# Will this change to a Trainium2 kernel pass its check?

The kernel runs 3 model parts in a row (pe, gru, lumina) on the 8 cores of one Trainium2 chip. It is written with Tile and Bass and kept as a source tree under src/, which a build step joins into one file. The check builds it, runs it in the instruction-level simulator with the race detector on, and compares the outputs with a reference. The source before the change passes.

## The change

~~~diff
--- a/src/common/banks.py
+++ b/src/common/banks.py
@@ -48,8 +48,8 @@
     ("rows1_early", (3,), "l_wo", "l_wo", ()),
     ("l_norm", (3, 4), "l_wo", "l_wo", ("rows1_early",)),
     ("down_late", (5,), "l_wo", "l_wo", ()),
-    ("shift2", (6,), "l_wo", "l_wo", ("part",)),
-    ("warm_wo2", (6,), "l_wo", "l_wo", ("part", "shift2")),
+    ("shift2", (6, 1), "l_wo", "l_wo", ("part",)),
+    ("warm_wo2", (2,), "l_wo", "l_wo", ("part",)),
     ("rows0_late", (7,), "l_wo", "l_wo", ("sum",)),
     ("gate", (0, 2, 3, 5), "l_ff", "l_ff", ()),
     ("gated", (1, 6, 4, 7), "l_ff", "l_ff", ()),
--- a/src/lumina/mlp.py
+++ b/src/lumina/mlp.py
@@ -3,19 +3,29 @@
 from src.lumina import mod, reduce
 from src.common.warm import warm
 from src.lumina.config import GATE_M, HC, INPUT_PARTS, KC, OWN, PARTS, TOKENS
-BANKS_GATE, BANKS_UP, BANKS_DOWN, BANKS_SUM, BANKS_ROWS, BANK_SHIFT = (banks.of(n) for n in ("gate", "gated", "part2", "sum2", "rows2", "shift2"))
+BANKS_GATE, BANKS_UP, BANKS_DOWN, BANKS_SUM, BANKS_ROWS, BANKS_SHIFT = (banks.of(n) for n in ("gate", "gated", "part2", "sum2", "rows2", "shift2"))
 AHEAD = 3
-def shift_columns(k, free):
-    nc, sb, ps = k.nc, k.sb, k.sb.bank(BANK_SHIFT)[:, 0 : 2 * HC]
+def shift_rows(k, free):
+    nc, sb, rows = k.nc, k.sb, []
     for pair in (*free, (k.dve, k.gains)):
         k.pe.after(*pair)
-    for i, (key, w) in enumerate((("l_gate", sb.l_w_gate), ("l_up", sb.l_w_up))):
-        for i_half in range(2):
-            k.stream.wait(k.pe, f"{key}{i_half}")
-        for j in range(HC):
-            for c in range(KC):
-                out = ps[:, HC * i + j : HC * i + j + 1]
-                inst = nc.tensor.matmul(out, lhsT=w[:, c, j * P : (j + 1) * P], rhs=sb.l_sh2[:, c : c + 1], start=(c == 0), stop=(c == KC - 1))
+    for i, (key, w, line, copy) in enumerate((("l_gate", sb.l_w_gate, k.act, nc.scalar.copy), ("l_up", sb.l_w_up, k.dve, nc.vector.tensor_copy))):
+        for part in range(2):
+            k.stream.wait(k.pe, f"{key}{part}")
+        ps = sb.bank(BANKS_SHIFT[i])
+        for c in range(KC):
+            j, lhs = c % 4, sb.l_sh2[:, c : c + 1].broadcast_to([P, 32])
+            inst = nc.tensor.matmul(ps[32 * j : 32 * j + 32], lhsT=lhs, rhs=w[:, c], start=c < 4, stop=c >= KC - 4, skip_group_check=True)
+        line.after(k.pe, k.pe.mark(inst))
+        rows.append((line, line.mark(copy(sb.l_srow[:, i], ps))))
+    return rows
+def shift_columns(k, rows):
+    nc, sb, ps = k.nc, k.sb, k.sb.bank(BANKS_SHIFT[0])[:, 0 : 2 * HC]
+    for pair in rows:
+        k.pe.after(*pair)
+    for n in range(2 * HC):
+        lhs = sb.l_srow[:, n // HC, n % HC * P : (n % HC + 1) * P]
+        inst = nc.tensor.matmul(ps[:, n : n + 1], lhsT=lhs, rhs=sb.k_32th[:, :], start=True, stop=True)
     k.dve.after(k.pe, k.pe.mark(inst))
     return k.dve.mark(nc.vector.tensor_copy(sb.l_bgu[:, :], ps))
 def hidden(k, shifted, past):
--- a/src/lumina/plan.py
+++ b/src/lumina/plan.py
@@ -62,6 +62,7 @@
     ("l_sh2", 1312, (P, 12), BF, "start", "end"),
     ("l_bgu", 1280, (P, 8), F32, "start", "end"),
     ("l_h2", V0 + 23296, (P, 12, 32), BF, "l_wo", "l_wo"),
+    ("l_srow", V0 + 24064, (P, 2, 512), BF, "l_wo", "l_wo"),
     ("l_hid", V0 + 24064, (P, 4, 256), BF, "l_ff", "l_down"),
     ("l_sg", V0 + 26112, (P, 2, 256), F32, "l_ff", "l_ff"),
     ("l_yt", V0 + 26112, (P, 12, 32), F32, "l_down", "end"),
--- a/src/schedule.py
+++ b/src/schedule.py
@@ -54,13 +54,14 @@
             early.keep()
             sixth.some(8)
             mark = early.rows()
-            shifted.append(mlp_of_lumina.shift_columns(k, free))
+            shifted.extend(mlp_of_lumina.shift_rows(k, free))
             k.pe.after(*mark)
             early_rows.append(mark)
         def send_rows(part, rows, *ready):
             k.x.to_first([y2[part].pieces(k, (0, rows, *ready))])
             y2[part].sent(k)
         x2 = lumina.middle(k, x, send_early, sixth.some)
+        shifts = mlp_of_lumina.shift_columns(k, shifted)
         mlp.output_chunk(k, y, 6, sixth.ps, sixth.mark)
         wide, narrow = mlp.late_rows(k, y, banks.of("rows0_late"))
         last_rows = (0, sb.pe_y0n[:, 0, 768:1024], (k.act, wide)), (8, sb.pe_y0n[0:32, 1, 768:1024], (k.act, narrow))
@@ -71,7 +72,7 @@
         tables.use(k, tables.SILU)
         y0.arrived(k, k.sp)
         k.x.arrived(k.sp, "h2b")
-        mlp_of_lumina.run(k, x2, shifted[0], (k.act, narrow), send_rows)
+        mlp_of_lumina.run(k, x2, shifts, (k.act, narrow), send_rows)
         k.x.departed(k.pool, k.x.so_far())
     y0.store(k, k.outs[0], slice(0, 768), (k.nc.sync,) * 2)
     with passage(k, "wide", (), (y1, y0_last)):
~~~

## Review

Nothing has been printed yet beyond the diff. The hunks in src/schedule.py put shift_rows where shift_columns stood and call shift_columns after lumina.middle. What surrounds send_early, what is in free, and which work stands between shift_rows, shift_columns and mlp_of_lumina.run?

~~~text
$ cat -n src/schedule.py | sed -n '1,80p'
1	from concourse import mybir
2	from src.common import banks, tables
3	from src.common.names import P
4	from src.common.results import Rows
5	from src.common.sections import passage
6	from src.common.warm import warm
7	from src.gru import layer as gru
8	from src.gru.output import rows as rows_of
9	from src.lumina import enter, fold, project
10	from src.lumina import layer as lumina
11	from src.lumina import mlp as mlp_of_lumina
12	from src.lumina.config import PARTS
13	from src.pe import layer as pe
14	from src.pe import mlp
15	def run(k):
16	    with k.tc.manual_schedule(engines={mybir.EngineType.SP}):
17	        stages(k)
18	def stages(k):
19	    sb = k.sb
20	    y0, y0_last, y1 = Rows(k, "y0", 10, 768), Rows(k, "y0_last", 10, 256), Rows(k, "y1", 6, 768)
21	    y2 = [Rows(k, f"y2{i}", 2, P * (chunks.stop - chunks.start)) for i, chunks in enumerate(PARTS)]
22	    with passage(k, "all", [row[0] for row in sb.rows], (y0,), (y1, y0_last, *y2)):
23	        y, entry, angles = pe.run(k)
24	        angles.spread(k)
25	        ones, folded, y0_rows = enter.blank(k), fold.Fold(k), mlp.RowsOf(k, y, banks.of("rows0"))
26	        weights = lumina.Late(k)
27	        g, late = gru.run(k, entry, weights.beside, folded, angles.make)
28	        x, free = enter.norm_and_send(k, g, late, lambda: y0_rows.turn(range(3)))
29	        weights.behind()
30	        folded.scale()
31	        folded.weights()
32	        last = rows_of(k, sb.l_xT[:, 0:6], (k.dve, x), banks.of("rows1_late"), sb.g_y1[:, 1], k.act)
33	        y0_rows.turn(range(3, 6))
34	        wide, narrow = y0_rows.copy(slice(0, 768))
35	        for line, mark in free:
36	            k.pe.after(line, mark)
37	        project.seed(k, folded, (0,))
38	        seventh = mlp.LateChunk(k, 7, banks.of("down_last"), [(k.act, last)])
39	        seventh.some(20)
40	        k.pe.after(k.act, narrow)
41	        project.seed(k, folded, (1,))
42	        blanked = enter.blank_rows(k)
43	        k.x.arrived(k.pool, "nall")
44	        wide_rows, narrow_rows = (0, sb.pe_y0n[:, 0, 0:768], (k.act, wide)), (8, sb.pe_y0n[0:32, 1, 0:768], (k.act, narrow))
45	        k.x.to_first([y0.pieces(k, wide_rows, narrow_rows), y1.pieces(k, (4, sb.g_y1[0:32, 1], (k.act, last)))])
46	        turns, v = project.run(k, folded, angles.mark, ones, seventh.some)
47	        early, shifted, early_rows = gru.Early(k, g), [], []
48	        k.pe.after(k.pool, blanked)
49	        mixed = lumina.weigh_heads(k, turns, v, early, lambda: mlp.output_chunk(k, y, 7, seventh.ps, seventh.mark))
50	        sixth = mlp.LateChunk(k, 6, banks.of("down_late"), [mixed[2]])
51	        def send_early():
52	            free = (k.act, k.act.n), (k.dve, k.dve.n)
53	            early.make()
54	            early.keep()
55	            sixth.some(8)
56	            mark = early.rows()
57	            shifted.append(mlp_of_lumina.shift_columns(k, free))
58	            k.pe.after(*mark)
59	            early_rows.append(mark)
60	        def send_rows(part, rows, *ready):
61	            k.x.to_first([y2[part].pieces(k, (0, rows, *ready))])
62	            y2[part].sent(k)
63	        x2 = lumina.middle(k, x, send_early, sixth.some)
64	        mlp.output_chunk(k, y, 6, sixth.ps, sixth.mark)
65	        wide, narrow = mlp.late_rows(k, y, banks.of("rows0_late"))
66	        last_rows = (0, sb.pe_y0n[:, 0, 768:1024], (k.act, wide)), (8, sb.pe_y0n[0:32, 1, 768:1024], (k.act, narrow))
67	        k.x.to_first([y0_last.pieces(k, *last_rows), y1.pieces(k, (0, sb.g_y1[0:64, 0], *early_rows))])
68	        for out in (y1, y0_last):
69	            out.sent(k)
70	        warm(k, banks.of("warm_wo2"), 10)
71	        tables.use(k, tables.SILU)
72	        y0.arrived(k, k.sp)
73	        k.x.arrived(k.sp, "h2b")
74	        mlp_of_lumina.run(k, x2, shifted[0], (k.act, narrow), send_rows)
75	        k.x.departed(k.pool, k.x.so_far())
76	    y0.store(k, k.outs[0], slice(0, 768), (k.nc.sync,) * 2)
77	    with passage(k, "wide", (), (y1, y0_last)):
78	        for out in (y1, y0_last):
79	            out.arrived(k, k.sp)
80	    y1.store(k, k.outs[1])
~~~

Lines 51-70 show shift_columns, whose place shift_rows takes, after early.rows has returned its mark and ahead of PE's wait for it, with free holding the ACT and DVE counts from before early.make, and sixth, late_rows and warm on banks in between. The diff edits src/common/banks.py: which tensors hold banks 6, 1 and 2 in l_wo, and what does the last tuple field mean?

~~~text
$ cat -n src/common/banks.py | sed -n '1,80p'
1	from src.common.stages import STAGES
2	ROWS = (
3	    ("tile", (0, 1), "start", "qkv", ()),
4	    ("q", (2,), "start", "qkv", ()),
5	    ("k", (3,), "start", "qkv", ()),
6	    ("pair", (4, 5), "start", "qkv", ()),
7	    ("v", (6,), "start", "qkv", ()),
8	    ("spare", (7,), "start", "qkv", ()),
9	    ("max", (0, 1, 2), "att", "att", ()),
10	    ("max_first", (1, 2, 3, 4), "att", "att", ("max",)),
11	    ("score", (3, 4, 5), "att", "att", ("max_first",)),
12	    ("out", (6, 7), "att", "att", ()),
13	    ("own", (1, 2), "att", "att", ("max", "max_first")),
14	    ("wo0", (0,), "att", "att", ("max",)),
15	    ("norm0", (1, 2), "att", "att", ("max", "max_first", "own")),
16	    ("wo1", (0,), "wo", "wo", ()),
17	    ("norm1", (1, 2), "wo", "wo", ()),
18	    ("up0", (3, 4, 0, 1), "wo", "up", ("wo1", "norm1")),
19	    ("wo2", (5,), "wo", "wo", ()),
20	    ("norm2", (6, 7), "wo", "wo", ()),
21	    ("up", (2, 5, 6, 7), "up", "up", ()),
22	    ("down", (0, 1, 2, 3), "down", "down", ()),
23	    ("rows0", (4, 7), "gru_out", "gru_out", ()),
24	    ("gate_rx", (0, 1), "gru", "gru", ()),
25	    ("gate_z", (2, 3), "gru", "gru", ()),
26	    ("gate_h", (4,), "gru", "gru", ()),
27	    ("state", (5, 6), "down", "gru", ()),
28	    ("warm_gru", (7,), "gru", "gru", ()),
29	    ("shift", (7, 3), "gru", "gru", ("gate_z", "warm_gru")),
30	    ("angles", (1,), "gru", "gru", ("gate_rx",)),
31	    ("late", (1, 3), "gru", "gru_out", ("gate_rx", "gate_z", "shift", "angles")),
32	    ("norm_x", (0, 2), "gru_out", "l_in", ()),
33	    ("rows1_late", (5,), "gru_out", "l_in", ()),
34	    ("down_last", (5,), "l_in", "l_qkv", ("rows1_late",)),
35	    ("warm_in", (3,), "l_in", "l_in", ()),
36	    ("pack", (0, 1, 2), "l_qkv", "l_qkv", ()),
37	    ("mean", (3, 4), "l_qkv", "l_qkv", ()),
38	    ("l_v", (6, 7), "l_qkv", "l_qkv", ()),
39	    ("l_score", (0, 1, 2), "l_att", "l_att", ()),
40	    ("l_max", (3, 4, 6), "l_att", "l_att", ()),
41	    ("l_out", (3, 4, 5), "l_att", "l_att", ("l_max",)),
42	    ("l_turn", (3, 4), "l_att", "l_att", ("l_max", "l_out")),
43	    ("l_row", (7, 2), "l_att", "l_att", ("l_score",)),
44	    ("warm_att", (7,), "l_att", "l_att", ("l_row",)),
45	    ("early", (7,), "l_att", "l_att", ("l_row", "warm_att")),
46	    ("part", (0, 1, 2, 6), "l_wo", "l_wo", ()),
47	    ("sum", (7, 0), "l_wo", "l_wo", ("part",)),
48	    ("rows1_early", (3,), "l_wo", "l_wo", ()),
49	    ("l_norm", (3, 4), "l_wo", "l_wo", ("rows1_early",)),
50	    ("down_late", (5,), "l_wo", "l_wo", ()),
51	    ("shift2", (6,), "l_wo", "l_wo", ("part",)),
52	    ("warm_wo2", (6,), "l_wo", "l_wo", ("part", "shift2")),
53	    ("rows0_late", (7,), "l_wo", "l_wo", ("sum",)),
54	    ("gate", (0, 2, 3, 5), "l_ff", "l_ff", ()),
55	    ("gated", (1, 6, 4, 7), "l_ff", "l_ff", ()),
56	    ("part2", (0, 1, 2, 6), "l_down", "l_down", ()),
57	    ("sum2", (3, 4, 2, 6), "l_down", "l_down", ("part2",)),
58	    ("rows2", (5, 7, 0, 1), "l_down", "l_down", ("part2",)),
59	)
60	def checked(rows):
61	    stage, table = STAGES.index, {}
62	    for i, (name, banks, first, last, _) in enumerate(rows):
63	        for other, others, a, b, _ in rows[:i]:
64	            meet = stage(first) <= stage(b) and stage(a) <= stage(last) and set(banks) & set(others)
65	            assert not meet or other in rows[i][4], (other, name)
66	        table[name] = banks
67	    return table
68	TABLE = checked(ROWS)
69	def of(name):
70	    banks = TABLE[name]
71	    return banks[0] if len(banks) == 1 else banks
~~~

The diff rewrites the shift functions in src/lumina/mlp.py. How do hidden and run consume the shift mark, l_bgu and banks, and is k.act or k.dve waited by anything that the old code ordered?

~~~text
$ cat -n src/lumina/mlp.py | sed -n '1,80p'
1	from src.common import banks
2	from src.common.names import ACT, ALU, P
3	from src.lumina import mod, reduce
4	from src.common.warm import warm
5	from src.lumina.config import GATE_M, HC, INPUT_PARTS, KC, OWN, PARTS, TOKENS
6	BANKS_GATE, BANKS_UP, BANKS_DOWN, BANKS_SUM, BANKS_ROWS, BANK_SHIFT = (banks.of(n) for n in ("gate", "gated", "part2", "sum2", "rows2", "shift2"))
7	AHEAD = 3
8	def shift_columns(k, free):
9	    nc, sb, ps = k.nc, k.sb, k.sb.bank(BANK_SHIFT)[:, 0 : 2 * HC]
10	    for pair in (*free, (k.dve, k.gains)):
11	        k.pe.after(*pair)
12	    for i, (key, w) in enumerate((("l_gate", sb.l_w_gate), ("l_up", sb.l_w_up))):
13	        for i_half in range(2):
14	            k.stream.wait(k.pe, f"{key}{i_half}")
15	        for j in range(HC):
16	            for c in range(KC):
17	                out = ps[:, HC * i + j : HC * i + j + 1]
18	                inst = nc.tensor.matmul(out, lhsT=w[:, c, j * P : (j + 1) * P], rhs=sb.l_sh2[:, c : c + 1], start=(c == 0), stop=(c == KC - 1))
19	    k.dve.after(k.pe, k.pe.mark(inst))
20	    return k.dve.mark(nc.vector.tensor_copy(sb.l_bgu[:, :], ps))
21	def hidden(k, shifted, past):
22	    nc, sb = k.nc, k.sb
23	    hid, half = {}, INPUT_PARTS[0].stop
24	    root = sb.l_rsall[:, :, :].rearrange("p r t -> p (r t)")
25	    k.act.after(k.dve, shifted)
26	    k.dve.after(k.dve, shifted)
27	    def products(w, ps, j, chunks):
28	        for c in chunks:
29	            inst = nc.tensor.matmul(ps, lhsT=w[:, c, j * P : (j + 1) * P], rhs=sb.l_h2all[:, :, c], start=(c == 0), stop=(c == KC - 1), skip_group_check=True)
30	        return inst
31	    pairs = [(j, *(sb.bank(banks_of[j])[:, 0:TOKENS] for banks_of in (BANKS_GATE, BANKS_UP))) for j in range(HC)]
32	    k.x.arrived(k.pe, "h2a")
33	    for j, gate, up in pairs:
34	        products(sb.l_w_gate, gate, j, range(half))
35	        if j == HC // 2:
36	            k.pe.after(*past)
37	        products(sb.l_w_up, up, j, range(half))
38	    k.x.arrived(k.pe, "h2b")
39	    k.x.arrived(k.dve, "root")
40	    for j, gate, up in pairs:
41	        sg, u = sb.l_sg[:, j % 2], sb.l_u[:, j % 2]
42	        k.dve.after(k.pe, k.pe.mark(products(sb.l_w_gate, gate, j, range(half, KC))))
43	        k.dve.after(k.dve, hid.get(j - 2))
44	        k.act.after(k.dve, k.dve.mark(nc.vector.tensor_mul(sg, gate, root)))
45	        silu = k.act.mark(nc.scalar.activation(out=sg, in_=sg, func=ACT.Silu, bias=sb.l_bgu[:, j : j + 1], scale=1.0))
46	        k.dve.after(k.pe, k.pe.mark(products(sb.l_w_up, up, j, range(half, KC))))
47	        k.dve.chain(nc.vector.tensor_mul(u, up, root))
48	        k.dve.after(k.act, silu)
49	        bias = sb.l_bgu[:, HC + j : HC + j + 1]
50	        hid[j] = k.dve.mark(nc.vector.scalar_tensor_tensor(out=sb.l_hid[:, j], in0=u, scalar=bias, in1=sg, op0=ALU.add, op1=ALU.mult))
51	    return hid
52	def run(k, x2_mark, shifted, past, follow):
53	    nc, sb = k.nc, k.sb
54	    hid = hidden(k, shifted, past)
55	    k.send_free = k.x.so_far()
56	    k.stream.wait(k.pe, "l_down")
57	    spreads = []
58	    def product(m, j):
59	        k.pe.after(k.dve, hid[j])
60	        w, out = sb.l_w_down[:, j, m * P : (m + 1) * P], sb.bank(BANKS_DOWN[m % 4])[:, 0:TOKENS]
61	        return nc.tensor.matmul(out, lhsT=w, rhs=sb.l_hid[:, j], start=(j == 0), stop=(j == HC - 1))
62	    for m in range(AHEAD):
63	        for j in range(HC - 1):
64	            product(m, j)
65	    for m in range(KC):
66	        ps = sb.bank(BANKS_DOWN[m % 4])[:, 0:TOKENS]
67	        if m >= 4:
68	            k.pe.after(*spreads[m - 4])
69	        for j in range(HC - 1 if m < AHEAD else 0, HC):
70	            inst = product(m, j)
71	        spreads.append(reduce.spread(k, m, ps, k.pe.mark(inst)))
72	        reduce.send(k, "ff", spreads, "h2b")
73	    k.dve.after(k.dve, x2_mark)
74	    for spread in spreads[8:]:
75	        k.pe.after(*spread)
76	    warm(k, BANKS_ROWS[0], 6)
77	    sums = [part_sums(k, half, chunks) for half, chunks in enumerate(PARTS)]
78	    for half, chunks in enumerate(PARTS):
79	        follow(half, sb.l_yn[:, P * chunks.start : P * chunks.stop], *output(k, half, sums[half]))
80	def part_sums(k, half, chunks):
~~~

banks.py line 51 put shift2 on bank 6 and the diff makes it 6 and 1, both also in part and in gated, which mlp.py lines 31-37 write early in hidden, and warm_wo2 moves to bank 2 of part. Open hazards: part readers, l_bgu copy against gated, l_srow bytes. Where are middle, part, sum and warm users defined?

~~~text
$ grep -rnE 'def (middle|output_chunk|late_rows|warm|arrived|make|keep|rows|turn|copy|some|send)\(|of\("(part|sum|l_norm|warm_wo2|rows0_late|rows1_early)"|"(part|sum|l_norm|rows1_early)"|32th|l_sh2|l_srow|\.gains' src
src/main.py:19:        self.gains = self.x2_moved = self.x2_read = 0
src/pe/first.py:28:    def turn(self, t):
src/pe/norm.py:16:def rows(k, s, t):
src/pe/norm.py:30:def turn(k, s, t, banks, spare, idle):
src/pe/layer.py:63:    def keep(n, bank, mark):
src/pe/layer.py:79:    k.gains = mod.gains(k)
src/pe/mlp.py:51:def output_chunk(k, y, m, ps, mark):
src/pe/mlp.py:80:    def some(self, count=HC):
src/pe/mlp.py:95:    def turn(self, chunks):
src/pe/mlp.py:102:    def copy(self, cols):
src/pe/mlp.py:107:def late_rows(k, y, bank):
src/pe/attention.py:86:def turn(k, s, j):
src/pe/attention.py:95:def keep(k, s, j):
src/gru/output.py:36:def rows(k, x, mark, bank, out, line):
src/gru/layer.py:41:    def make(self):
src/gru/layer.py:43:    def keep(self):
src/gru/layer.py:47:    def rows(self):
src/gru/layer.py:49:        return k.act, output.rows(k, k.sb.g_yT[:, :, :], (k.act, self.kept), banks.of("rows1_early"), k.sb.g_y1[:, 0], k.act)
src/gru/state.py:33:def turn(k, g, s, zh, new, between):
src/gru/state.py:45:def keep(k, g, s):
src/schedule.py:65:        wide, narrow = mlp.late_rows(k, y, banks.of("rows0_late"))
src/schedule.py:70:        warm(k, banks.of("warm_wo2"), 10)
src/common/warm.py:1:def warm(k, bank, count):
src/common/banks.py:46:    ("part", (0, 1, 2, 6), "l_wo", "l_wo", ()),
src/common/banks.py:47:    ("sum", (7, 0), "l_wo", "l_wo", ("part",)),
src/common/banks.py:48:    ("rows1_early", (3,), "l_wo", "l_wo", ()),
src/common/banks.py:49:    ("l_norm", (3, 4), "l_wo", "l_wo", ("rows1_early",)),
src/common/banks.py:51:    ("shift2", (6,), "l_wo", "l_wo", ("part",)),
src/common/banks.py:52:    ("warm_wo2", (6,), "l_wo", "l_wo", ("part", "shift2")),
src/common/banks.py:53:    ("rows0_late", (7,), "l_wo", "l_wo", ("sum",)),
src/common/stream.py:29:    def arrived(self, line, i):
src/common/results.py:19:    def arrived(self, k, line):
src/common/consts.py:9:    ("k_32th", 3968, (P, 1), BF, "start", "end"),
src/common/consts.py:27:    nc.gpsimd.memset(sb.k_32th[:, :], 1 / 32)
src/common/rope.py:14:    def turn(self, k, jobs, spread):
src/common/vectors.py:49:def turn(k, batch, bank):
src/common/exchange.py:10:    def send(self, key, dst, src, behind=None, apart=False, **pattern):
src/common/exchange.py:39:    def arrived(self, line, key):
src/lumina/reduce.py:12:def send(k, key, spreads, behind):
src/lumina/output.py:6:BANKS, BANKS_SUM, BANKS_NORM, BANK_SPARE = (banks.of(n) for n in ("part", "sum", "l_norm", "warm_wo2"))
(52 lines in all)
~~~

The definition of middle is not among the lines shown; line 27 of src/common/consts.py sets k_32th to 1/32, and line 6 of src/lumina/output.py binds BANK_SPARE to warm_wo2, whose bank the diff changes. What does src/lumina/output.py put on BANK_SPARE, and where do part, sum and the early hook stand relative to it?

~~~text
$ cat -n src/lumina/output.py | sed -n '1,80p'
1	from src.common import banks, consts, norm
2	from src.common.names import P
3	from src.common.warm import warm
4	from src.lumina import mod, reduce
5	from src.lumina.config import EPS, GATE_A, INPUT_PARTS, KC, OWN, PARTS, TOKENS, WIDTH
6	BANKS, BANKS_SUM, BANKS_NORM, BANK_SPARE = (banks.of(n) for n in ("part", "sum", "l_norm", "warm_wo2"))
7	def partials(k, mixed):
8	    nc, sb = k.nc, k.sb
9	    spreads, banks_of = [], lambda m: sb.bank(BANKS[m % 4])[:, 0:TOKENS]
10	    for i in range(2):
11	        k.stream.wait(k.pe, f"l_w_o{i}")
12	    def product(m, chunk):
13	        if m >= 4 and chunk == 0:
14	            k.pe.after(*spreads[m - 4])
15	        for h in ((0, 1), (2,))[chunk]:
16	            k.pe.after(*mixed[h])
17	        w = sb.l_w_o[:, chunk, m * P : (m + 1) * P]
18	        return nc.tensor.matmul(banks_of(m), lhsT=w, rhs=sb.l_mix[:, chunk], start=chunk == 0, stop=chunk == 1)
19	    for m in range(4):
20	        product(m, 0)
21	    for m in range(KC):
22	        if m >= 4:
23	            product(m, 0)
24	        mark = k.pe.mark(product(m, 1))
25	        spreads.append(reduce.spread(k, m, banks_of(m), mark))
26	        reduce.send(k, "att", spreads, "nall")
27	def finish(k, x_mark, idle, fill):
28	    nc, sb = k.nc, k.sb
29	    idle()
30	    parts = []
31	    k.dve.after(k.dve, x_mark)
32	    for part, chunks in enumerate(PARTS):
33	        x2 = sb.l_x2[:, chunks]
34	        reduce.gated(k, "att", part, BANKS_SUM[part], GATE_A, x2)
35	        rounded = k.dve.mark(nc.vector.tensor_add(sb.l_x2b[:, chunks], x2, sb.l_xT[:, chunks]))
36	        x2_mark = k.dve.mark(nc.vector.tensor_add(x2, x2, sb.l_xT[:, chunks]))
37	        parts += [(sb.l_x2b[:, m], k.dve, rounded) for m in range(chunks.start, chunks.stop)]
38	    total = norm.sums(k, parts, BANKS_NORM[0], OWN)
39	    def gather(part, mark):
40	        chunks = INPUT_PARTS[part]
41	        k.pool.after(k.dve, mark)
42	        k.x.gather(f"h2{'ab'[part]}", sb.l_h2all[:, :, chunks].rearrange("p r c t -> p r (c t)"), sb.l_h2[:, chunks].rearrange("p c t -> p (c t)"), (k.pool, "att1"))
43	    steps = norm.split_norm(
44	        k, x2_mark, sb.l_x2[:, :, :], total, sb.l_c[:, :, :], sb.l_sq2[:, :, :], sb.l_rstd[:, 1], sb.l_rstd[:, 0], KC, OWN, WIDTH,
45	        consts.eps(k, EPS), BANKS_NORM, sb.l_h2[:, :, :], sb.l_g2[:, :], INPUT_PARTS, gather,
46	    )
47	    next(steps)
48	    warm(k, BANK_SPARE, 3)
49	    k.pool.after(k.act, norm.finish(steps))
50	    k.x.gather("root", sb.l_rsall[:, :, :], sb.l_rstd[:, 0])
51	    fill()
52	    return x2_mark
~~~

Line 1 of src/common/warm.py defines the function that schedule.py line 70 calls on bank warm_wo2. What region of the bank does warm write, and with what waits?

~~~text
$ cat -n src/common/warm.py | sed -n '1,12p'
1	def warm(k, bank, count):
2	    rhs = k.sb.k_mats[:, :, :].rearrange("p a b -> p (a b)")
3	    for _ in range(count):
4	        k.nc.tensor.matmul(k.sb.bank(bank), lhsT=k.sb.k_ident[:, :], rhs=rhs, start=True, stop=True)
~~~

Lines 51 and 107 of src/pe/mlp.py define output_chunk and late_rows, which stand in schedule.py lines 64-65 between shift_columns and hidden. Which engines do they wait for, and does either make PE or ACT wait for the DVE?

~~~text
$ cat -n src/pe/mlp.py | sed -n '48,125p'
48	    k.pool.after(k.dve, mark)
49	    bias = k.sb.v_bdls[:, :].unsqueeze(2).broadcast_to([P, KC, cols.stop - cols.start])
50	    k.x2_moved = k.pool.mark(k.nc.gpsimd.tensor_add(k.sb.pe_x2[:, :, cols], k.sb.pe_x2e[:, :, cols], bias))
51	def output_chunk(k, y, m, ps, mark):
52	    k.dve.after(k.pe, mark)
53	    y[m] = k.dve.mark(
54	        k.nc.vector.scalar_tensor_tensor(
55	            out=k.sb.pe_y0[:, m], in0=ps, scalar=vectors.col(k, "pe_ls_m", m), in1=k.sb.pe_x2[:, m], op0=ALU.mult, op1=ALU.add
56	        )
57	    )
58	def down(k, act, follow):
59	    nc, sb = k.nc, k.sb
60	    y = {}
61	    k.dve.after(k.pool, k.x2_moved)
62	    for m in range(NOW):
63	        ps = sb.bank(BANKS_DOWN[m % 4])[:, 0:OWN]
64	        k.pe.after(k.act, act[HC // 2])
65	        k.pe.after(k.dve, y.get(m - 4))
66	        for j in range(HC):
67	            if m == 0:
68	                k.pe.after(k.act, act[j])
69	                if j % 4 == 0:
70	                    k.stream.wait(k.pe, f"w_dn{j // 4}")
71	            inst = nc.tensor.matmul(ps, lhsT=sb.w_dn[:, j, m * P : (m + 1) * P], rhs=sb.pe_hid[:, j], start=(j == 0), stop=(j == HC - 1))
72	        output_chunk(k, y, m, ps, k.pe.mark(inst))
73	        follow(m, y[m])
74	    k.down_done = k.pe.n
75	    return y
76	class LateChunk:
77	    def __init__(self, k, m, bank, free=()):
78	        self.k, self.free, self.next = k, free, 0
79	        self.ps, self.cols = k.sb.bank(bank)[:, 0:OWN], slice((m - NOW) * P, (m - NOW + 1) * P)
80	    def some(self, count=HC):
81	        k = self.k
82	        if not self.next:
83	            k.stream.wait(k.pe, "w_dn_last")
84	            for pair in self.free:
85	                k.pe.after(*pair)
86	        for j in range(self.next, min(self.next + count, HC)):
87	            inst = k.nc.tensor.matmul(self.ps, lhsT=k.sb.w_dn_last[:, j, self.cols], rhs=k.sb.pe_hid[:, j], start=(j == 0), stop=(j == HC - 1), skip_group_check=True)
88	        self.next += count
89	        if self.next >= HC:
90	            self.mark = k.pe.mark(inst)
91	class RowsOf:
92	    def __init__(self, k, y, banks):
93	        self.k, self.y = k, y
94	        self.a, self.b = k.sb.bank_bf(banks[0]), k.sb.bank_bf(banks[1])[0:32]
95	    def turn(self, chunks):
96	        k, sb = self.k, self.k.sb
97	        for m in chunks:
98	            k.pe.after(k.dve, self.y[m])
99	            k.nc.tensor.transpose(self.a[:, m * P : (m + 1) * P], sb.pe_y0[:, m, 0:P], sb.k_ident[:, :])
100	            inst = k.nc.tensor.transpose(self.b[:, m * P : (m + 1) * P], sb.pe_y0[:, m, P:OWN], sb.k_ident[:, :])
101	        self.turned = k.pe.mark(inst)
102	    def copy(self, cols):
103	        k, sb = self.k, self.k.sb
104	        k.act.after(k.pe, self.turned)
105	        wide = k.act.mark(k.nc.scalar.copy(sb.pe_y0n[:, 0, cols], self.a[:, cols]))
106	        return wide, k.act.mark(k.nc.scalar.copy(sb.pe_y0n[0:32, 1, cols], self.b[:, cols]))
107	def late_rows(k, y, bank):
108	    nc, sb, n = k.nc, k.sb, (KC - NOW) * P
109	    a, b, cols = sb.bank_bf(bank)[:, 0:n], sb.bank_bf(bank)[0:32, n : 2 * n], slice(NOW * P, KC * P)
110	    for m in range(NOW, KC):
111	        k.pe.after(k.dve, y[m])
112	        at = slice((m - NOW) * P, (m - NOW + 1) * P)
113	        nc.tensor.transpose(a[:, at], sb.pe_y0[:, m, 0:P], sb.k_ident[:, :])
114	        inst = nc.tensor.transpose(b[:, at], sb.pe_y0[:, m, P:OWN], sb.k_ident[:, :])
115	    k.act.after(k.pe, k.pe.mark(inst))
116	    wide = k.act.mark(nc.scalar.copy(sb.pe_y0n[:, 0, cols], a))
117	    return wide, k.act.mark(nc.scalar.copy(sb.pe_y0n[0:32, 1, cols], b))
~~~

Late_rows makes PE wait for y[6], a DVE mark issued after the l_bgu copy, so gated cannot overtake it. The tile l_srow is still open: what else lies on V0+24064 to V0+26112 in l_wo, and which tenants precede it there in src/lumina/plan.py?

~~~text
$ cat -n src/lumina/plan.py | sed -n '1,80p'
1	from src.common.names import BF, F32, P
2	from src.pe.plan import A0, W_DN
3	W0 = 68608
4	V0 = 4096
5	L0, L1 = A0, A0 + 29184 + 18048
6	ROWS = (
7	    ("l_w_qkv", W0, (P, 12, 576), BF, "down", "l_qkv"),
8	    ("l_w_o", W0 + 13824, (P, 2, 1536), BF, "down", "l_wo"),
9	    ("l_w_mod", W_DN, (P, 12, 1152), BF, "start", "qkv"),
10	    ("l_w_gate", W0 + 47616, (P, 12, 512), BF, "gru", "l_ff"),
11	    ("l_w_up", W0 + 59904, (P, 12, 512), BF, "gru", "l_ff"),
12	    ("l_w_down", W0 + 72192, (P, 4, 1536), BF, "gru", "l_down"),
13	    ("l_silu", 3264, (P, 12), BF, "start", "wo"),
14	    ("l_modown", 3296, (P, 9), F32, "start", "gru"),
15	    ("l_mod", 3360, (P, 8, 9), F32, "start", "end"),
16	    ("l_g1", 3648, (P, 12), F32, "start", "end"),
17	    ("l_g2", 3712, (P, 12), F32, "start", "end"),
18	    ("l_th", 3776, (P, 12), F32, "start", "gru"),
19	    ("l_c0", 3872, (P, 12), F32, "start", "gru"),
20	    ("l_nT", L0 + 25856, (P, 6, 32), BF, "l_in", "l_in"),
21	    ("l_cx", L0 + 26240, (P, 6, 32), F32, "l_in", "l_in"),
22	    ("l_sqx", L0 + 27008, (P, 6, 32), BF, "l_in", "l_in"),
23	    ("l_rx", L0 + 27392, (P, 2, 32), F32, "l_in", "l_in"),
24	    ("l_nall", L0 + 7680, (P, 8, 6, 32), BF, "up", "l_qkv"),
25	    ("l_sh", 3936, (P, 12), BF, "start", "end"),
26	    ("l_brow", W0 + 22272, (P, 576), BF, "gru", "l_qkv"),
27	    ("l_f0", L0 + 5120, (P, 576), F32, "gru", "l_in"),
28	    ("l_f1", L0 + 10752, (P, 576), F32, "gru", "l_in"),
29	    ("l_f2", L0 + 13056, (P, 576), F32, "gru", "l_in"),
30	    ("l_f3", L0 + 15360, (P, 576), F32, "gru", "l_in"),
31	    ("l_f4", L0 + 52480, (P, 576), F32, "gru", "l_in"),
32	    ("l_f5", W0 + 19968, (P, 576), F32, "gru", "l_in"),
33	    ("l_xT", L1, (P, 12, 32), BF, "l_in", "l_wo"),
34	    ("l_angx", W0 + 84480, (P, 8, 2, 32, 2), BF, "gru", "l_in"),
35	    ("l_angn", L0 + 7424, (P, 2, 2, 32), BF, "up", "l_in"),
36	    ("l_cosT", W0 + 86784, (P, 256), BF, "gru", "l_qkv"),
37	    ("l_sinT", W0 + 87296, (P, 256), BF, "gru", "l_qkv"),
38	    ("l_recv", V0, (P, 8, 384), BF, "l_in", "l_down"),
39	    ("l_h2all", V0 + 6144, (P, 8, 12, 32), BF, "l_in", "l_ff"),
40	    ("l_sq", V0 + 18432, (P, 3, 256), BF, "l_qkv", "l_qkv"),
41	    ("l_rs", V0 + 19968, (P, 3, 256), F32, "l_qkv", "l_qkv"),
42	    ("l_ln", V0 + 23040, (P, 3, 256), F32, "l_qkv", "l_qkv"),
43	    ("l_qg", V0 + 26112, (P, 3, 256), BF, "l_qkv", "l_qkv"),
44	    ("l_t1", V0 + 27648, (P, 3, 256), BF, "l_qkv", "l_qkv"),
45	    ("l_t2", V0 + 29184, (P, 3, 256), BF, "l_qkv", "l_qkv"),
46	    ("l_qa", W_DN + 19456, (P, 3, 256), BF, "gru", "l_att"),
47	    ("l_ka", W_DN + 20992, (P, 3, 256), BF, "gru", "l_att"),
48	    ("l_va", W_DN + 22528, (P, 2, 3, 66), BF, "gru", "l_att"),
49	    ("l_PT", V0 + 35328, (P, 3, 2, 256), BF, "l_att", "l_att"),
50	    ("l_mixt", V0 + 38400, (P, 2, 192), BF, "l_att", "l_att"),
51	    ("l_rec", V0 + 40448, (P, 3, 2), F32, "l_att", "l_att"),
52	    ("l_m2", V0 + 42496, (P, 6), BF, "l_att", "l_att"),
53	    ("l_mix", V0 + 42528, (P, 2, 256), BF, "l_in", "l_wo"),
54	    ("l_send", V0 + 43552, (P, 8, 12, 32), BF, "l_wo", "l_down"),
55	    ("l_x2", V0 + 18432, (P, 12, 32), F32, "l_wo", "l_down"),
56	    ("l_x2b", V0 + 19968, (P, 12, 32), BF, "l_wo", "l_wo"),
57	    ("l_c", V0 + 20736, (P, 12, 32), F32, "l_wo", "l_wo"),
58	    ("l_sq2", V0 + 22272, (P, 12, 32), BF, "l_wo", "l_wo"),
59	    ("l_rstd", V0 + 23040, (P, 2, 32), F32, "l_wo", "l_wo"),
60	    ("l_rsall", V0 + 33536, (P, 8, 32), F32, "l_in", "l_ff"),
61	    ("l_u", V0 + 19968, (P, 2, 256), F32, "l_ff", "l_ff"),
62	    ("l_sh2", 1312, (P, 12), BF, "start", "end"),
63	    ("l_bgu", 1280, (P, 8), F32, "start", "end"),
64	    ("l_h2", V0 + 23296, (P, 12, 32), BF, "l_wo", "l_wo"),
65	    ("l_hid", V0 + 24064, (P, 4, 256), BF, "l_ff", "l_down"),
66	    ("l_sg", V0 + 26112, (P, 2, 256), F32, "l_ff", "l_ff"),
67	    ("l_yt", V0 + 26112, (P, 12, 32), F32, "l_down", "end"),
68	    ("l_y", V0 + 29696, (P, 12, 32), BF, "l_down", "end"),
69	    ("l_yn", V0 + 30464, (32, 1536), BF, "l_down", "end"),
70	)
~~~

The output.py lines show warm on BANK_SPARE after next(steps), with no wait of its own, so bank 2 needs the last part readers done. Where is middle built, where does k_32th already serve, and do other products write partition groups of 32 as the diff does?

~~~text
$ grep -rnE 'middle|send_early|finish\(|partials\(|k_32th|32 \* |l_gate|l_up|def spread|idle\(|so_far' src
src/pe/first.py:50:    def spread(self, i, *parts):
src/pe/output.py:62:    def finish(self):
src/pe/output.py:63:        return self.k.dve, self.norm.finish(self.h2, vectors.col(self.k, "pe_b_m", 0, KC))
src/pe/output.py:70:    ready = first.finish()
src/pe/output.py:85:    second.finish()
src/pe/output.py:89:    done = third.finish()
src/pe/layer.py:75:        k.x.departed(line, k.x.so_far())
src/pe/attention.py:43:    def finish():
src/gru/steps.py:17:        inst = k.nc.tensor.matmul(out[32 * j : 32 * j + 32, 0:n], lhsT=lhs, rhs=rhs, start=start, stop=stop, skip_group_check=True)
src/gru/load.py:21:            at = 32 * j + 16 * twice
src/schedule.py:51:        def send_early():
src/schedule.py:63:        x2 = lumina.middle(k, x, send_early, sixth.some)
src/schedule.py:75:        k.x.departed(k.pool, k.x.so_far())
src/common/norm.py:18:def finish(steps):
src/common/norm.py:47:    def finish(self, out, bias):
src/common/consts.py:9:    ("k_32th", 3968, (P, 1), BF, "start", "end"),
src/common/consts.py:27:    nc.gpsimd.memset(sb.k_32th[:, :], 1 / 32)
src/common/rope.py:5:    def spread(self, k, jobs, parts=range(4)):
src/common/exchange.py:49:    def so_far(self):
src/lumina/reduce.py:6:def spread(k, m, ps, mark):
src/lumina/output.py:7:def partials(k, mixed):
src/lumina/output.py:27:def finish(k, x_mark, idle, fill):
src/lumina/output.py:29:    idle()
src/lumina/output.py:49:    k.pool.after(k.act, norm.finish(steps))
src/lumina/layer.py:18:    def spread(self, k):
src/lumina/layer.py:24:    output.partials(k, mixed)
src/lumina/layer.py:26:def middle(k, x, idle, fill):
src/lumina/layer.py:27:    return output.finish(k, x, idle, fill)
src/lumina/mlp.py:12:    for i, (key, w) in enumerate((("l_gate", sb.l_w_gate), ("l_up", sb.l_w_up))):
src/lumina/mlp.py:55:    k.send_free = k.x.so_far()
src/lumina/project.py:41:            rows = ps[32 * i : 32 * i + 32]
src/lumina/fold.py:27:                out = sb.bank(bank)[32 * j : 32 * j + 32, 0:n]
src/lumina/fold.py:49:        rows, by = sb.l_brow[:, at : at + n], sb.k_32th[:, :].broadcast_to([P, out.shape[1] if turned else P])
src/lumina/enter.py:18:    idle()
src/lumina/enter.py:38:def spread_angles(k, batch):
src/lumina/load.py:15:    for key, dst, name in (("l_gate", sb.l_w_gate, "lumina_w_gate"), ("l_up", sb.l_w_up, "lumina_w_up")):
~~~

In src/lumina/plan.py l_ln (l_qkv) precedes l_srow, and l_h2 ends at 23296+768=24064. Gru/steps.py line 17 already writes groups of 32; layer.py lines 24-27 run partials and then finish. Which engines read the part banks in src/lumina/reduce.py, and do the free counts cover them?

~~~text
$ cat -n src/lumina/reduce.py | sed -n '1,60p'
1	from src.common.names import P
2	from src.lumina import mod
3	from src.lumina.config import OWN, PARTS
4	def count(part):
5	    return PARTS[part].stop - PARTS[part].start
6	def spread(k, m, ps, mark):
7	    dst, src = k.sb.l_send[:, :, m], ps.rearrange("p (s t) -> p s t", t=OWN)
8	    line, copy = ((k.act, k.nc.scalar.copy), (k.dve, k.nc.vector.tensor_copy))[m % 2]
9	    line.after(k.pe, mark)
10	    k.x.departed(line, k.send_free)
11	    return line, line.mark(copy(dst, src))
12	def send(k, key, spreads, behind):
13	    for i, chunks in enumerate(PARTS):
14	        if len(spreads) == chunks.stop:
15	            for line, mark in spreads[-2:]:
16	                k.pool.after(line, mark)
17	            dst = k.sb.l_recv[:, :, :].rearrange("p r (m t) -> p r m t", t=OWN)[:, :, chunks].rearrange("p r m t -> p r (m t)")
18	            k.x.scatter(f"{key}{i}", dst, k.sb.l_send[:, :, chunks].rearrange("p s m t -> p s (m t)"), (k.pool, behind))
19	def total(k, key, part, bank):
20	    k.x.arrived(k.pe, f"{key}{part}")
21	    return sums(k, PARTS[part], bank)
22	def sums(k, chunks, bank):
23	    cols, n = slice(chunks.start * OWN, chunks.stop * OWN), (chunks.stop - chunks.start) * OWN
24	    ps = k.sb.bank(bank)[:, 0:n]
25	    for r in range(8):
26	        inst = k.nc.tensor.matmul(ps, lhsT=k.sb.k_ident[:, :], rhs=k.sb.l_recv[:, r, cols], start=(r == 0), stop=(r == 7))
27	    return ps.rearrange("p (m t) -> p m t", t=OWN), k.pe.mark(inst)
28	def gated(k, key, part, bank, which, out):
29	    sums, mark = total(k, key, part, bank)
30	    gate = mod.vector(k, which, PARTS[part].start, count(part)).unsqueeze(2).broadcast_to([P, count(part), OWN])
31	    k.dve.after(k.pe, mark)
32	    return k.dve.chain(k.nc.vector.tensor_mul(out, sums, gate))
~~~

Tenants of other plans could lie on l_srow's bytes, V0+24064 onward with V0=4096, that is 28160 to 30208. Which rows in the whole of src/ are live in l_wo or end just before it, and where do their bases lie?

~~~text
$ grep -rnE '^(A0|W_DN|V0|[A-Z]+[0-9]*, ?[A-Z0-9]+|[A-Z]+[0-9]*) = .*[0-9]|"(l_in|l_qkv|l_att|l_wo|l_ff|l_down|end|gru_out|gru)", \(?\)?|\("[a-z].*"(l_wo|l_ff|l_down|end)"\),$' src/pe/plan.py
11:    ("w_dn_last", W_DN, (P, 32, 2 * P), BF, "att", "l_wo"),
38:    ("pe_x2", A0, (P, 8, 160), F32, "up", "l_wo"),
50:    ("pe_hid", A0 + 29184, (P, 32, 160), BF, "wo", "l_wo"),
51:    ("pe_y0", A0 + 19200, (P, 8, 160), BF, "down", "l_wo"),
52:    ("pe_y0n", A0 + 21760, (P, 2, 1024), BF, "down", "l_wo"),
~~~

The rows of src/lumina/plan.py are known, but a placement check and the tenants of the gru plan are not yet printed. Which gru rows and which overlap asserts does src/ hold, and how does the line class turn a mark into a wait?

~~~text
$ grep -rnE 'assert |\("g_[a-z0-9A-Z_]+", .*"(l_att|l_wo|l_ff|l_down|end)"|def (after|mark|chain|wait)\(|wait_ge|then_inc' src
src/gru/plan.py:8:    ("g_w_o", W0 + 55296, (P, 6, 768), BF, "down", "l_wo"),
src/gru/plan.py:12:    ("g_hT", G0 + 1920, (P, 6, 7, 32), BF, "down", "l_wo"),
src/gru/plan.py:18:    ("g_b_o", G0 + 11520, (1, 768), BF, "down", "l_wo"),
src/gru/plan.py:23:    ("g_y1", W_DN + 16384, (P, 2, 768), BF, "gru", "l_wo"),
src/gru/plan.py:24:    ("g_yT", A0 + 17664, (P, 6, 64), BF, "gru", "l_wo"),
src/gru/steps.py:86:    assert not pieces
src/common/arena.py:20:            assert a[1] % 32 == 0 and FIRST + a[1] + row_bytes(a[2], a[3]) <= END, a
src/common/arena.py:22:                assert not clash(a, b), (a, b)
src/common/sections.py:14:            line.e.nop().then_inc(fin, 1)
src/common/banks.py:65:            assert not meet or other in rows[i][4], (other, name)
src/common/lines.py:7:    def mark(self, inst):
src/common/lines.py:8:        inst.then_inc(self.sem, 1)
src/common/lines.py:11:    def chain(self, inst):
src/common/lines.py:15:    def after(self, line, value):
src/common/lines.py:17:            self.e.wait_ge(line.sem, value)
src/common/lines.py:23:        engine.dma_start(out=out, in_=in_).then_inc(self.sem, 16)
src/common/lines.py:28:            line.e.wait_ge(self.sem, self.n)
src/common/stream.py:14:        self.sp.e.dma_start(out=out, in_=in_).then_inc(self.sems[lane], 16)
src/common/stream.py:25:    def wait(self, line, key):
src/common/stream.py:33:            line.e.wait_ge(self.sems[lane], value)
src/common/results.py:18:        k.nc.gpsimd.nop().then_inc(self.out, 1)
src/common/results.py:23:        line.e.nop().then_inc(self.got, 1)
src/common/vectors.py:30:    assert i + count <= rows
src/common/exchange.py:38:                    gpsimd.nop().then_inc(sem, value)
src/common/exchange.py:42:            line.e.wait_ge(sem, value)
src/common/exchange.py:47:            line.e.wait_ge(sem, value)
src/common/exchange.py:54:                line.e.wait_ge(sem, count)
src/build.py:87:            assert isinstance(n.ctx, ast.Load) and n.lineno == n.end_lineno, f"{at}: not supported"
~~~

The start, stop and rounding rules of src/gru/steps.py stay unread beyond line 17. Bank and order hazards are worked through on printed lines. Does the changed kernel pass the check with its partition groups and its bf16 row?

## Verdict

1. The change replaces single-column products by row sums in four groups of 32 partitions on banks 6 and 1, copied to l_srow, then eight products with k_32th after lumina.middle.
2. Banks 6, 1 and 2 belong to part. Its readers are ACT and DVE (reduce.py 8-11). Free (schedule.py 52) is taken after partials, and PE waits for both counts before shift_rows, so those writes and warm on bank 2 (output.py 48) are ordered.
3. Shift_columns rewrites bank 6 after PE waits for both row copies. Gated rewrites banks 1 and 6: late_rows (pe/mlp.py 111) makes PE wait for y[6], a DVE mark after the l_bgu copy. The warm calls now use bank 2, away from that copy.
4. L_srow spans V0+24064 to V0+26112, between l_h2 and l_sg. L_ln filled this range in l_qkv, and arena.py 22 asserts against clashes, so a tenant living through l_qkv into l_wo is excluded. L_hid follows on DVE, after its wait for the PE products.
5. Values: each group sums three of twelve chunks; 128 rows times 1/32 give the whole sum. Start at c<4 and stop at c>=8 frame each group; gru/steps.py 17 writes such groups.
6. Open: ACT now waits behind PE for l_gate; the stream's issue conditions and the bf16 tolerance were not read. DVE already waited so, and both likely hold. The heaviest risk, gated over the l_bgu copy, is closed.

Forecast: passes.

## The check

~~~text
tile_stack_pe_gru_lumina.py: 47 modules, 2438 lines
Relative error of output 0 in the simulator: 2.944e-03
Relative error of output 1 in the simulator: 4.072e-03
Relative error of output 2 in the simulator: 4.550e-03
1 passed
~~~

## What the pass rests on

The changed kernel passed, with errors between 2.944e-03 and 4.550e-03. The new copies into l_srow depend on line.after(k.pe, ...) in shift_rows, through src/common/lines.py. When does after really place a wait, and does mark alone still increment the semaphore?

~~~text
$ cat -n src/common/lines.py | sed -n '1,30p'
1	class Line:
2	    def __init__(self, tc, engine, name):
3	        self.e, self.name = engine, name
4	        self.sem = tc.alloc_semaphore(f"line_{name}")
5	        self.n = 0
6	        self.seen = {}
7	    def mark(self, inst):
8	        inst.then_inc(self.sem, 1)
9	        self.n += 1
10	        return self.n
11	    def chain(self, inst):
12	        value = self.mark(inst)
13	        self.after(self, value)
14	        return value
15	    def after(self, line, value):
16	        if value and self.seen.get(line.name, 0) < value:
17	            self.e.wait_ge(line.sem, value)
18	            self.seen[line.name] = value
19	class Batch:
20	    def __init__(self, tc, name):
21	        self.name, self.sem, self.n = name, tc.alloc_semaphore(f"batch_{name}"), 0
22	    def load(self, engine, out, in_):
23	        engine.dma_start(out=out, in_=in_).then_inc(self.sem, 16)
24	        self.n += 16
25	        return self
26	    def done(self, line):
27	        if line.seen.get(self.name, 0) < self.n:
28	            line.e.wait_ge(self.sem, self.n)
29	            line.seen[self.name] = self.n
~~~

The ACT copy in shift_rows follows early.rows on ACT, and src/gru/layer.py lines 41-49 hold make, keep and rows. Which PE marks do ACT and DVE wait for there, just before the new copies?

~~~text
$ cat -n src/gru/layer.py | sed -n '30,52p'
30	    def beside(parts):
31	        return lambda: [part() for part in parts]
32	    fills = {3: (fold.scale, fold.scale), 4: (fold.scale, fold.scale), 5: (fold.scale, fold.keep_shift)}
33	    steps.run(k, g, entry.last, {0: start, 4: beside((angles, fold.shift)), 5: seed}, fills)
34	    tables.use(k, tables.ATTENTION)
35	    return g, late
36	class Early:
37	    def __init__(self, k, g):
38	        self.k, self.g, self.part = k, g, output.Output(k, 0, 2, (banks.of("early"),))
39	    def seed(self, i):
40	        self.part.seed((i,))
41	    def make(self):
42	        self.made = self.part.add(self.g, 0)
43	    def keep(self):
44	        k = self.k
45	        k.act.after(k.pe, self.made)
46	        self.kept = k.act.mark(k.nc.scalar.copy(k.sb.g_yT[:, :, :], self.part.banks[0]))
47	    def rows(self):
48	        k = self.k
49	        return k.act, output.rows(k, k.sb.g_yT[:, :, :], (k.act, self.kept), banks.of("rows1_early"), k.sb.g_y1[:, 0], k.act)
~~~

Whether an early read of banks 6 and 1 is taken for a race or for a bad read depends on how sb.bank is made. Where is bank defined, and is it one tensor for all users?

~~~text
$ grep -rnE 'def bank|def bank_bf|psum|PSUM|class Arena|\.bank =' src/common
src/common/arena.py:16:class Arena:
src/common/arena.py:27:        self._psum = nc.alloc_psum_tensor("psum_banks", [P, 8 * BANK], F32)
src/common/arena.py:30:        return [*(self._whole[n][tuple(slice(None) for _ in shapes[n])] for n in names), self._psum[:, :]]
src/common/arena.py:31:    def bank(self, first, count=1):
src/common/arena.py:32:        return self._psum[:, first * BANK : (first + count) * BANK]
src/common/arena.py:33:    def bank_bf(self, first, count=1):
~~~

Arena.py lines 27-32 give every bank as a slice of one PSUM tensor, and lines.py shows mark incrementing independently of after; layer.py line 45 waits only for the earlier Early products. Does losing the wait between the row products and their copies give a data race?

In shift_rows of src/lumina/mlp.py, line.after(k.pe, k.pe.mark(inst)) holds the ACT copy of bank 6 and the DVE copy of bank 1 until the twelve products of each row are written. The patch keeps the increment, so every later count is the same, and drops the wait. The copies then stand behind older PE marks, while PE may still be writing the same PSUM bytes. The bank is one tensor for all users, so the race detector, not the ownership check, should object.

~~~diff
--- a/src/lumina/mlp.py
+++ b/src/lumina/mlp.py
@@ -16,7 +16,7 @@
         for c in range(KC):
             j, lhs = c % 4, sb.l_sh2[:, c : c + 1].broadcast_to([P, 32])
             inst = nc.tensor.matmul(ps[32 * j : 32 * j + 32], lhsT=lhs, rhs=w[:, c], start=c < 4, stop=c >= KC - 4, skip_group_check=True)
-        line.after(k.pe, k.pe.mark(inst))
+        k.pe.mark(inst)
         rows.append((line, line.mark(copy(sb.l_srow[:, i], ps))))
     return rows
 def shift_columns(k, rows):
~~~

Data race: the simulator stops with RaceCondition in PSUM, likely between the copy into l_srow on ACT or DVE and a matmul of shift_rows on PE, with no deadlock.

~~~text
tile_stack_pe_gru_lumina.py: 47 modules, 2438 lines
E   concourse.bass_interp.WorkerRaceCondition: Worker process crashed during simulation: 1 (exit code 1), 2 (exit code 1), 3 (exit code 1), 4 (exit code 1), 5 (exit code 1), 6 (exit code 1), 7 (exit code 1), 8 (exit code 1)
E   Worker 1 raised bass_rust.PsumBankConflict: PSUM bank conflict (core 0): PE WRITE(psum_banks) and the earlier DVE READ(psum_banks) both use PSUM bank 1, partitions 0-31, and nothing orders them: the earlier instruction is DVE instruction #263 and engine PE is only synchronized with DVE instructions through #262. Two engines may not access one 2048-byte PSUM bank within the same 32-partition quadrant at the same time, reads included and whether or not their bytes overlap (here partitions 0-127 on DVE and 0-31 on PE): the bank is one single-ported RAM per partition and the hardware does not arbitrate. On trn2 the NEFF runs to completion and NRT reports TRAINIUM_NC_ERROR_TYPE_PSUM_COLLISION (NRT_EXEC_COMPLETED_WITH_ERR, code 1004), a colliding read can return corrupted data and a colliding Activation or DVE write is mostly dropped; measured for every pairing of a PE write, an Activation read or write and a DVE read or write in one block, clean across quadrants and across banks. Order the two with a semaphore wait, or put them on different banks. (neuron-cc's scheduler fences such pa
E   Prior Instruction I-5411 : DVE TensorCopy out=[dt.bfloat16@timed_kernel/l_srow_233_set+512:[[1024, 128], [1, 512]]] in=[dt.float32@psum_banks_set+512:[[4096, 128], [1, 512]]]  update:S[line_dve]++1 layer=timed_kernel
E   Current Instruction I-5399 :  PE Matmult wait:S[stream_3]>=144 out=[dt.float32@psum_banks_set+512:[[4096, 32], [1, 512]]] in=[dt.bfloat16@timed_kernel/l_w_up_179_set:[[6144, 128], [1, 512]], dt.bfloat16@timed_kernel/l_sh2_230_set:[[12, 128], [0, 32]]] start_tensor_calc=True stop_tensor_calc=False tile_size=(128, 32) tile_position=(0, 0)  layer=timed_kernel
E   Prior READ AP: PhysicalAccessPattern(ap=[[4096, 128], [1, 512]], offset=512, dtype=dt.float32, dynamic_ap_info=None, memref='psum_banks', memsetref='psum_banks_set', shape_register=None, bass_ap=None)
E   Current WRITE AP: PhysicalAccessPattern(ap=[[4096, 32], [1, 512]], offset=512, dtype=dt.float32, dynamic_ap_info=None, memref='psum_banks', memsetref='psum_banks_set', shape_register=None, bass_ap=None)
E   Prior Instruction Traceback:
E     File "test_sim_stack_pe_gru_lumina.py", line 1161, in test_tile_stack_pe_gru_lumina
E       _rtest()
E     File "test_sim_stack_pe_gru_lumina.py", line 867, in test_tile_stack_pe_gru_lumina
E       _ret = tile_stack_pe_gru_lumina_kernel(tc, ins, outs)
E     File "src/main.py:35, in tile_stack_pe_gru_lumina_kernel
E       schedule__run(k)
E     File "src/schedule.py:17, in schedule__run
E       schedule__stages(k)
E     File "src/schedule.py:63, in schedule__stages
E       x2 = lumina_layer__middle(k, x, send_early, sixth.some)
E     File "src/lumina/layer.py:27, in lumina_layer__middle
E       return lumina_output__finish(k, x, idle, fill)
E     File "src/lumina/output.py:29, in lumina_output__finish
E       idle()
E     File "src/schedule.py:57, in send_early
E       shifted.extend(lumina_mlp__shift_rows(k, free))
E     File "src/lumina/mlp.py:20, in lumina_mlp__shift_rows
E       rows.append((line, line.mark(copy(sb.l_srow[:, i], ps))))
E   Current Instruction Traceback:
E     File "test_sim_stack_pe_gru_lumina.py", line 1161, in test_tile_stack_pe_gru_lumina
E       _rtest()
E     File "test_sim_stack_pe_gru_lumina.py", line 867, in test_tile_stack_pe_gru_lumina
E       _ret = tile_stack_pe_gru_lumina_kernel(tc, ins, outs)
E     File "src/main.py:35, in tile_stack_pe_gru_lumina_kernel
E       schedule__run(k)
E     File "src/schedule.py:17, in schedule__run
E       schedule__stages(k)
E     File "src/schedule.py:63, in schedule__stages
E       x2 = lumina_layer__middle(k, x, send_early, sixth.some)
E     File "src/lumina/layer.py:27, in lumina_layer__middle
E       return lumina_output__finish(k, x, idle, fill)
E     File "src/lumina/output.py:29, in lumina_output__finish
E       idle()
...
E       shifted.extend(lumina_mlp__shift_rows(k, free))
E     File "src/lumina/mlp.py:18, in lumina_mlp__shift_rows
E       inst = nc.tensor.matmul(ps[32 * j : 32 * j + 32], lhsT=lhs, rhs=w[:, c], start=c < 4, stop=c >= lumina_config__KC - 4, skip_group_check=True)
E   (The other workers' errors are in this exception's `raised`, and on stderr.)
1 failed
~~~

## Why

In src/lumina/mlp.py, shift_rows lets ACT copy bank 6 and DVE copy bank 1 into l_srow after a wait for the PE mark of each row's last product. The changed kernel passed with these waits. Without them, worker 1 reported that nothing orders the DVE copy and a PE matmul reading l_w_up, both on PSUM bank 1. Both waits were removed together and only the DVE conflict is printed, so ACT's wait is not isolated; nor are the waits in free or the move of warm_wo2.

The try forecast RaceCondition; the printed name is PsumBankConflict, which the message applies whether or not the bytes overlap.

In these runs, versions whose shift copies out of PSUM waited for the mark of the last product passed, and the version whose row copies lacked that wait failed.

Read before the verdict: src/schedule.py:1-80, src/common/banks.py:1-80, src/lumina/mlp.py:1-80, src/lumina/output.py:1-80, src/common/warm.py:1-12, src/pe/mlp.py:48-125, src/lumina/plan.py:1-80, src/lumina/reduce.py:1-60.
